# Will this change to a Trainium2 kernel pass its check?

The kernel runs 3 model parts in a row (f5, fnetb, gmlpl) on the 8 cores of one Trainium2 chip. It is written with Tile and Bass and kept as a source tree under src/, which a build step joins into one file. The check builds it, runs it in the instruction-level simulator with the race detector on, and compares the outputs with a reference. The source before the change passes.

## The change

~~~diff
--- a/src/fnetb/config.py
+++ b/src/fnetb/config.py
@@ -4,5 +4,5 @@
 KH = KD // 2
 EPS = 1e-6
 HALF_D = D // 2
-WARM_MIX, WARM_NORM, WARM_END, WARM_STEP, WARM_SHARE, WARM_SPREAD = 26, 16, 12, 5, 4, 6
+WARM_MIX, WARM_NORM, WARM_END, WARM_STEP, WARM_SHARE, WARM_SPREAD = 20, 5, 12, 5, 4, 6
 
--- a/src/fnetb/layer.py
+++ b/src/fnetb/layer.py
@@ -1,13 +1,12 @@
 from src.common.norm import Norm
 from src.common.warm import Pulse, warm
 from src.fnetb import ffn, mix, norm1, partial
-from src.fnetb.config import EPS, WARM_MIX, WARM_NORM, WARM_STEP
+from src.fnetb.config import EPS, WARM_NORM, WARM_STEP
 def mixed(nc, arena, s, f, consts, i):
     x, x_own = f.x[i], (f.xp, f.x2)[i]
     mix.over_features(nc, arena, s, f, x_own, mix.over_tokens(nc, arena, s, f, x))
-    s.up("pe", warm(nc, arena, consts, 4, WARM_MIX))
-    s.keep(x[:, :, :], f.ct[:, :, :, :], f.uT[:, :, :], f.cosd[:, :, :], f.sind[:, :, :], x_own[:, :], f.z[:, :], consts.all[:, :],
-           *arena.banks(*range(8)), by="pe act dve")
+    s.keep(x_own[:, :], f.z[:, :], by="dve")
+    s.keep(x[:, :, :], f.ct[:, :, :, :], f.uT[:, :, :], f.cosd[:, :, :], f.sind[:, :, :], *arena.banks(0, 2, 6), by="pe act dve")
 def fed(nc, arena, s, f, cols, consts, i, stream):
     norm = Norm(nc, s, EPS, f.stats[:, :, :], f.mv[:, :], f.rstd[:, :], consts.minus_half[:, :])
     pulse = Pulse(nc, arena, s, consts, 2, WARM_STEP)
--- a/src/fnetb/norm1.py
+++ b/src/fnetb/norm1.py
@@ -17,7 +17,7 @@
         for c in range(3):
             k, src = 3 * h + c, out[:, c * MINE : (c + 1) * MINE]
             g, b = cols.col(f"g_a{i}", k), cols.col(f"b_a{i}", k)
-            if h == 0:
+            if k < 4:
                 s.wait(nc.vector, turned)
                 marks.append(s.up("dve", nc.vector.tensor_scalar(f.xT[:, k, :], src, g, b, ALU.mult, ALU.add)))
             else:
--- a/src/schedule.py
+++ b/src/schedule.py
@@ -12,6 +12,7 @@
 from src.fnetb import layer as fnet
 from src.fnetb import loads, norm2, tables, vectors
 from src.fnetb.config import WARM_END as FN_WARM_END
+from src.fnetb.config import WARM_MIX as FN_WARM_MIX
 from src.fnetb.config import WARM_SHARE, WARM_SPREAD, WARM_STEP
 from src.fnetb.plan import Buffers as FnetBuffers
 from src.gmlpl import gate, total
@@ -127,6 +128,7 @@
             with open_to(tc, *(r[:, :] for r in f.mixr), *y0, sems=5 if i == 0 else 3, tied=False) as cc:
                 with sections.open(f"mixed{i}", "pe act dve") as s:
                     fnet.mixed(nc, arena, s, f, consts, i)
+                keep_warm(nc, arena, sections, consts, 4, FN_WARM_MIX)
                 to_sibling(tc, cc, [crossed(f.mixr[h], f.mixp[h]) for h in range(2)])
                 if i == 0:
                     to_first(tc, cc, y0_moves(b), 3)
~~~

## Review

Nothing has been printed beyond the diff, which moves warm-up matmuls out of the mixed section, splits and shortens the s.keep list of mixed in layer.py, and shifts one norm1 branch from h == 0 to k < 4. That changes the engine choice in src/fnetb/norm1.py for k equal to 3. Which engine waits, marks and semaphore counts does the full norm1.py use in both branches?

~~~text
$ cat -n src/fnetb/norm1.py | sed -n '1,60p'
1	from concourse import mybir
2	from src.fnetb.config import HALF_D, KD, MINE
3	ALU, ACTF = mybir.AluOpType, mybir.ActivationFunctionType
4	def first_norm(nc, arena, s, f, cols, consts, i, norm):
5	    norm.finish()
6	    norm.bias(f.nbias[:, :])
7	    lo, hi = slice(0, HALF_D), slice(HALF_D, 2 * HALF_D)
8	    scaled = (norm.by_dve(f.zn[:, lo], f.z[:, lo]), norm.by_act(f.zn[:, hi], f.z[:, hi], f.nbias[:, :]))
9	    marks = []
10	    for h in range(2):
11	        s.wait(nc.tensor, scaled[h])
12	        out = arena.bank16(h, 3 * MINE)
13	        for c in range(3):
14	            k = 3 * h + c
15	            last = nc.tensor.transpose(out[:, c * MINE : (c + 1) * MINE], f.zn[:, k * 128 : (k + 1) * 128], consts.eye)
16	        turned = s.up("pe", last)
17	        for c in range(3):
18	            k, src = 3 * h + c, out[:, c * MINE : (c + 1) * MINE]
19	            g, b = cols.col(f"g_a{i}", k), cols.col(f"b_a{i}", k)
20	            if h == 0:
21	                s.wait(nc.vector, turned)
22	                marks.append(s.up("dve", nc.vector.tensor_scalar(f.xT[:, k, :], src, g, b, ALU.mult, ALU.add)))
23	            else:
24	                s.wait(nc.scalar, turned)
25	                marks.append(s.up("act", nc.scalar.activation(f.xT[:, k, :], src, ACTF.Identity, bias=b, scale=g)))
26	    s.wait(nc.gpsimd, *scaled)
27	    s.wait(nc.gpsimd, s.up("pool", nc.gpsimd.tensor_tensor(f.res[:, :], f.zn[:, :], f.ga[:, :], ALU.mult)))
28	    return marks, s.up("pool", nc.gpsimd.tensor_tensor(f.res[:, :], f.res[:, :], f.bab[:, :], ALU.add))
~~~

The diff places keep_warm after the mixed section in src/schedule.py. What do the first lines of schedule.py, including the imports, say about sections and tiles?

~~~text
$ cat -n src/schedule.py | sed -n '1,80p'
1	from concourse import bass, mybir
2	from src.common.arena import F32, Arena, Region
3	from src.common.columns import Columns
4	from src.common.consts import Consts
5	from src.common.exchange import gather_columns, gather_halves, open_to, scatter_columns, scatter_rows, share_tokens, stored_by_first, to_first, to_sibling
6	from src.common.section import Sections
7	from src.common.stream import Stream, chunks
8	from src.common.warm import Pulse, keep_warm
9	from src.f5 import attention, front, modulate, project, tail
10	from src.f5.config import BLOCK, D, WARM_MIX, WARM_MOD
11	from src.f5.plan import Buffers
12	from src.fnetb import layer as fnet
13	from src.fnetb import loads, norm2, tables, vectors
14	from src.fnetb.config import WARM_END as FN_WARM_END
15	from src.fnetb.config import WARM_SHARE, WARM_SPREAD, WARM_STEP
16	from src.fnetb.plan import Buffers as FnetBuffers
17	from src.gmlpl import gate, total
18	from src.gmlpl import norm as gm_norm
19	from src.gmlpl import project as gm_project
20	from src.gmlpl import tables as gm_tables
21	from src.gmlpl.config import MINE, WARM_PARTS
22	from src.gmlpl.plan import Buffers as GmlpBuffers
23	ORDERED = (mybir.EngineType.PE, mybir.EngineType.Activation, mybir.EngineType.DVE, mybir.EngineType.Pool, mybir.EngineType.SP)
24	K = 1024
25	ZONES = dict(ffn=(0, 64 * K), fnet=(64 * K, 54 * K), proj=(118 * K, 16 * K), front=(134 * K, 49 * K), f5=(183 * K, 15 * K + 512), small=(198 * K + 512, 512), const=(199 * K, 5 * K), ct=(204 * K, 2 * K), act=(158 * K, 25 * K))
26	def first_loads(nc, stream, b, early, cols, consts, ins):
27	    x = [(dst, chunks(ins["f5_x"][256 * (2 - i) : 256 * (3 - i), :])) for i, dst in enumerate(b.x.all())]
28	    cs = [(b.cs[:, i, 2 * a : 2 * a + 2, :], chunks(ins["f5_" + n][256 * (2 - a) : 256 * (3 - a), :])) for i, n in enumerate(("cos", "sin")) for a in range(3)]
29	    names = [("b_q", "f5_b_q"), ("b_k", "f5_b_k"), ("b_v", "f5_b_v")] + [(f"{v}_a{i}", f"fnetb_{v}_a{i}") for i in (0, 1) for v in "gb"] + [("g_g", "gmlpl_g_a0"), ("g_b", "gmlpl_b_a0")]
30	    names += [("b_up", "f5_b_up"), ("b_up0", "fnetb_b_m0up"), ("b_up1", "fnetb_b_m1up")]
31	    stream.load([*consts.early(nc), x[0], x[1]])
32	    stream.together([early.load("cond", ins["f5_cond"][0, :]), early.load("b_mod", ins["f5_b_mod"])], nc.scalar)
33	    stream.together(cs)
34	    stream.together([cols.load(name, ins[src]) for name, src in names], nc.scalar)
35	    w_mod = b.w_mod.loads(ins["f5_w_mod"])
36	    stream.load([w_mod[0], x[2], w_mod[1]])
37	    stream.load([(dst[:, :, :], chunks(ins["f5_w_" + n])) for n, dst in (("q", b.wq), ("k", b.wk), ("v", b.wv))])
38	    stream.load(consts.late(nc))
39	def own_rows(b, ins, me):
40	    return [(b.x_own[BLOCK * i : BLOCK * (i + 1), :], ins["f5_x"][bass.ds(me * BLOCK + 256 * (2 - i), BLOCK), :]) for i in range(3)]
41	def crossed(recv, part):
42	    return [(recv[0:64, :], part[64:, :]), (recv[64:, :], part[0:64, :])]
43	def blocks_of(out, rows, n):
44	    return [(out[256 * (n - 1 - k) : 256 * (n - k), :].rearrange("(c i) d -> i c d", i=BLOCK), rows[BLOCK * k : BLOCK * (k + 1), :, :]) for k in range(n)]
45	def y0_moves(b):
46	    return [(lambda r: b.y0_half[:, r, :], b.y[0:64, 384:]), (lambda r: b.y0[:, r, :], b.y[64:, :]), (lambda r: b.y0_rest[:, r, :], b.y_rest[:, :])]
47	def y0_shared(out, x):
48	    late = out[256:, :].rearrange("(b j h i) d -> h b i j d", b=2, j=4, h=2)
49	    return [(late[h, 1 - n][:, :, 0:384], x[64 * h + 32 * n : 64 * h + 32 * n + 32, :, :]) for h in range(2) for n in range(2)]
50	def y0_sent(out, b):
51	    early = [(out[0:256, 0:768].rearrange("(c i) d -> i c d", i=BLOCK), b.y0[:, :, :])]
52	    return early + blocks_of(out[256:, 384:768], b.y0_half, 2) + blocks_of(out[:, 768:], b.y0_rest, 3)
53	def gmlp_loads(stream, g, own, ins, me):
54	    w = ins["gmlpl_w_in0"]
55	    for row in (g.bv, g.bpos, g.bout):
56	        stream.tc.nc.gpsimd.memset(row[:, :], 0.0)
57	    wp = ins["gmlpl_w_pos0"].rearrange("(c u q) t -> u c q t", c=8, u=2)
58	    bp = ins["gmlpl_b_pos0"].rearrange("(c u q) o -> o u c q", c=8, u=2)
59	    stream.together([(g.wp_rows[:, u, :], wp[u]) for u in range(2)])
60	    stream.load([(g.w_v[:, :, :], chunks(w[:, bass.ds(me * MINE + 3072, MINE)])), (g.w_u[:, :, :], chunks(w[:, bass.ds(me * MINE, MINE)]))])
61	    stream.load([(g.bv[0:1, :], ins["gmlpl_b_in0"][bass.ds(me * MINE + 3072, MINE)].unsqueeze(0))])
62	    stream.load([own.load("b_u", ins["gmlpl_b_in0"][bass.ds(me * MINE, MINE)])])
63	    stream.load([(dst[:, :], ins["gmlpl_" + n].partition_broadcast(128)) for n, dst in (("g_s0", g.gs), ("b_s0", g.bs))])
64	    stream.together([(g.bpos[0:1, u * 128 : (u + 1) * 128], bp[:, u]) for u in range(2)])
65	    stream.load([(g.w_out[:, :, :], chunks(ins["gmlpl_w_out0"])), (g.bout[0:1, :], ins["gmlpl_b_out0"].unsqueeze(0))])
66	def run(tc, ins, outs):
67	    nc = tc.nc
68	    ins = {k: v[(slice(None),) * len(v.shape)] for k, v in ins.items()}
69	    outs = [v[:, :] for v in outs]
70	    arena = Arena(nc, 206 * K)
71	    const = Region(*ZONES["const"])
72	    consts = Consts(arena, const)
73	    early = Columns(arena, const, "early", [("cond", 8), ("b_mod", 6)])
74	    parts = [("b_q", 1), ("b_k", 1), ("b_v", 1)] + [(f"{v}_a{i}", 6) for i in (0, 1) for v in "gb"]
75	    cols = Columns(arena, const, "vectors", parts + [("g_g", 8), ("g_b", 8), ("b_up", 16), ("b_up0", 12), ("b_up1", 12)])
76	    own = Columns(arena, const, "own", [("b_u", 3)])
77	    b = Buffers(arena, ZONES)
78	    f = FnetBuffers(arena, ZONES)
79	    g = GmlpBuffers(arena, ZONES, 36 * K)
80	    sections, stream = Sections(tc), Stream(tc)
~~~

schedule.py line 128 opens the mixed section for the engines pe, act and dve, which leaves open how keep and close treat a listed tile and engine. What do keep, up, wait and the section's open and close do in src/common/section.py?

~~~text
$ cat -n src/common/section.py | sed -n '1,80p'
1	from contextlib import contextmanager
2	LINES = ("pe", "act", "dve", "pool", "dma")
3	class Section:
4	    def __init__(self, sems):
5	        self.sems, self.count, self.done, self.kept = sems, dict.fromkeys(sems, 0), {}, []
6	    def up(self, line, ins, *final):
7	        step = 16 if line == "dma" else 1
8	        self.count[line] += step
9	        ins.then_inc(self.sems[line], step)
10	        mark = (self.sems[line], self.count[line])
11	        if final:
12	            self.done.setdefault(mark, []).extend(final)
13	        return mark
14	    def wait(self, engine, *marks):
15	        for mark in marks:
16	            if mark is not None:
17	                engine.wait_ge(*mark)
18	    def at(self, mark, *tensors):
19	        self.done.setdefault(mark, []).extend(tensors)
20	    def keep(self, *tensors, by):
21	        self.kept.append((tensors, by))
22	    def close(self):
23	        for line, n in self.count.items():
24	            if n:
25	                self.done.setdefault((self.sems[line], n), [])
26	        for tensors, by in self.kept:
27	            for line in by.split():
28	                self.done[(self.sems[line], self.count[line])].extend(tensors)
29	class Sections:
30	    def __init__(self, tc):
31	        self.tc, self.turn = tc, dict.fromkeys(LINES, 0)
32	        self.sems = {line: [tc.alloc_semaphore(f"{line}_{i}") for i in range(2)] for line in LINES}
33	    @contextmanager
34	    def open(self, name, lines):
35	        sems = {}
36	        for line in lines.split():
37	            sems[line] = self.sems[line][self.turn[line] % 2]
38	            self.turn[line] += 1
39	        s = Section(sems)
40	        with self.tc.tile_critical(name=name, done=s.done):
41	            yield s
42	            s.close()
~~~

layer.py line 7 calls mix.over_tokens and mix.over_features, whose banks and engines decide whether the shorter list (banks 0, 2, 6) is complete. Which banks, tiles and engines does src/fnetb/mix.py touch?

~~~text
$ cat -n src/fnetb/mix.py | sed -n '1,70p'
1	from src.fnetb import partial
2	from src.fnetb.config import HALF_D, KH, MINE, SLOTS
3	def over_tokens(nc, arena, s, f, x):
4	    marks = []
5	    for k in range(KH):
6	        out = arena.bank(k, 2 * MINE)
7	        for j in range(SLOTS):
8	            last = nc.tensor.matmul(out, x[:, j, k * 128 : (k + 1) * 128], f.ct[:, j, :, :], start=j == 0, stop=j == SLOTS - 1)
9	        done = s.up("pe", last)
10	        if k % 2:
11	            s.wait(nc.vector, done)
12	            marks.append(s.up("dve", nc.vector.tensor_copy(f.uT[:, k, :], out)))
13	        else:
14	            s.wait(nc.scalar, done)
15	            marks.append(s.up("act", nc.scalar.copy(f.uT[:, k, :], out)))
16	    return marks
17	def over_features(nc, arena, s, f, x_own, marks):
18	    for h in range(2):
19	        at = slice(h * HALF_D, (h + 1) * HALF_D)
20	        out = arena.bank(6 + h, HALF_D)
21	        for k in range(KH):
22	            if h == 0:
23	                s.wait(nc.tensor, marks[k])
24	            for part, table in enumerate((f.cosd, f.sind)):
25	                last = nc.tensor.matmul(out, f.uT[:, k, part * MINE : (part + 1) * MINE], table[:, k, at], start=k + part == 0, stop=k == KH - 1 and part == 1)
26	        partial.leave(nc, s, f, h, out, s.up("pe", last), f.mixp, x_own)
~~~

mix.py line 26 hands x_own to partial.leave. Which engines read and write f.z and mixr in src/fnetb/partial.py, and with which waits?

~~~text
$ cat -n src/fnetb/partial.py | sed -n '1,60p'
1	from concourse import mybir
2	from src.fnetb.config import HALF_D
3	ALU = mybir.AluOpType
4	def leave(nc, s, f, h, psum, made, part, add, *waits):
5	    at = slice(h * HALF_D, (h + 1) * HALF_D)
6	    s.wait(nc.scalar, made)
7	    sent = s.up("act", nc.scalar.copy(part[h][:, :], psum), part[h][:, :])
8	    s.wait(nc.vector, sent, *waits)
9	    return s.up("dve", nc.vector.tensor_tensor(f.z[:, at], psum, add[:, at], ALU.add))
10	def arrive(nc, s, f, h, recv, norm, pulse):
11	    at = slice(h * HALF_D, (h + 1) * HALF_D)
12	    added = s.up("dve", nc.vector.tensor_tensor(f.z[:, at], f.z[:, at], recv[h][:, :], ALU.add))
13	    pulse(added)
14	    s.wait(nc.vector, added)
15	    norm.part(h, f.z[:, at])
~~~

layer.py line 10 uses arena.banks and norm1.py line 12 uses arena.bank16, so the bank mapping decides which accesses share a bank. How does src/common/arena.py define banks and bank16?

~~~text
$ cat -n src/common/arena.py | sed -n '1,80p'
1	from concourse import mybir
2	F32, BF16 = mybir.dt.float32, mybir.dt.bfloat16
3	BANK = 512
4	def nbytes(shape, dtype):
5	    n = 4 if dtype == F32 else 2
6	    for s in shape[1:]:
7	        n *= s
8	    return (n + 31) // 32 * 32
9	class Region:
10	    def __init__(self, at, size):
11	        self.at, self.end, self.next = at, at + size, at
12	    def take(self, shape, dtype):
13	        at = self.next
14	        self.next += nbytes(shape, dtype)
15	        assert self.next <= self.end, f"region overflows by {self.next - self.end} bytes"
16	        return at
17	class Arena:
18	    def __init__(self, nc, size):
19	        self.nc = nc
20	        block = nc.alloc_sbuf_tensor("arena", [128, size], mybir.dt.uint8)
21	        self.base, self.size = nc.lookup_mloc(block).addr, size
22	        self.psum = [nc.alloc_psum_tensor(f"banks{i}", [128, 2 * BANK], F32) for i in range(4)]
23	    def place(self, name, at, shape, dtype=BF16):
24	        assert 0 <= at and at + nbytes(shape, dtype) <= self.size, (name, at)
25	        return self.nc.alloc_sbuf_tensor_at(name, list(shape), dtype, offset=self.base + at)
26	    def bank(self, b, cols=BANK, rows=128, at=0):
27	        at += (b % 2) * BANK
28	        return self.psum[b // 2][:rows, at : at + cols]
29	    def bank16(self, b, cols=2 * BANK, rows=128, at=0):
30	        at += (b % 2) * 2 * BANK
31	        return self.psum[b // 2][:, :].bitcast(BF16)[:rows, at : at + cols]
32	    def banks(self, *numbers):
33	        return [self.psum[i][:, :] for i in sorted({b // 2 for b in numbers})]
~~~

The done marks are keyed by semaphore and count in section.py lines 10 to 28, and the rules of tile_critical remain open: what an unlisted tile, or an engine not named in by, means. Which docs pages describe tile_critical and its done marks?

~~~text
$ grep -rnE 'tile_critical|done=|done mark' docs
(library or docs, not printed)
~~~

The grep pointed to docs/trainium-docs/programming-models/02-tile.md lines 118 to 160 for the critical-section rules, and to line 160 for a tensor that is left out. What do lines 112 to 172 say of a listed tile and of a tensor that is left out?

~~~text
$ cat -n docs/trainium-docs/programming-models/02-tile.md | sed -n '112,172p'
(library or docs, not printed)
~~~

For sections with done=, page line 168 asks that a listed tile be finished at its value, and by line 160 the drains stay, and a warning is given, when done= omits a tensor placed with alloc_sbuf_tensor_at. mix.py lines 5 to 26 use banks k below KH and 6 plus h, and leave reads x_own on DVE only in the printed lines. The value of KH has not been printed. What values do D, KD, KH, MINE and SLOTS have in src/fnetb/config.py, and are banks 0, 2 and 6 then enough?

~~~text
$ cat -n src/fnetb/config.py | sed -n '1,10p'
1	T, D, FF, LAYERS = 512, 768, 3072, 2
2	MINE, HALF_FF = 128, FF // 2
3	KD, KF, SLOTS = D // 128, HALF_FF // 128, T // MINE
4	KH = KD // 2
5	EPS = 1e-6
6	HALF_D = D // 2
7	WARM_MIX, WARM_NORM, WARM_END, WARM_STEP, WARM_SHARE, WARM_SPREAD = 26, 16, 12, 5, 4, 6
~~~

config.py gives KH as 3, so banks 0 to 2 and 6 to 7 lie in the pairs 0, 1 and 3 that banks(0, 2, 6) returns. In norm1.py, bank 1 would be read on DVE and ACT. What does lib/concourse/race_detector.pyi say of semaphore waits?

~~~text
$ grep -rnE '[Ss]emaphore|wait|monoton|order' lib/concourse/race_detector.pyi
(library or docs, not printed)
~~~

The race_detector stub names a SemaphoreRace class at line 42 and semaphore updates at line 169. What does the stub say in lines 36 to 100 about which accesses conflict?

~~~text
$ cat -n lib/concourse/race_detector.pyi | sed -n '36,100p'
(library or docs, not printed)
~~~

The stub lines 44 to 49 count reads by two engines of one PSUM bank as a conflict if they fall within one 32-partition quadrant and nothing orders them, and norm1.py would read bank 1 on DVE and ACT. Do the docs exempt reads?

~~~text
$ grep -rnE 'PSUM_COLLISION|PsumBankConflict|PSUM bank.*(two engines|collision|conflict)|two engines.*PSUM' docs
(library or docs, not printed)
~~~

The docs grep showed no exemption for reads: the PSUM page, line 206, says the detector reports different engines that use the same bank and quadrant with no order between them, whichever bytes they touch. In norm1.py that fits bank 1, read by DVE for k = 3 and by ACT for k = 4 and 5. Does the check report this pair?

## Verdict

1. The change moves the warm matmuls out of the mixed section, splits and shortens mixed's keep list, cuts WARM_MIX and WARM_NORM and gives xT column 3 to DVE.
2. Keep lists: config.py and mix.py give banks 0 to 2, 6 and 7; arena.py lines 32 to 33 map banks(0, 2, 6) to their pairs. In mixed, partial.py line 9 is the access to x_own and z, on DVE, so the dve count is a true finishing value. With done=, by line 153 of the Tile page, later code that has a dependency on what the body does with a listed tile is made to wait for the value given for it.
3. PSUM in norm1.py: before, bank 0 was read by DVE and bank 1 by ACT. Now, for h = 1, DVE reads bank 1 for k = 3 and ACT reads it for k = 4 and 5. Both wait only for turned; nothing orders them, and Tile adds no waits between the instructions of a section's body. partial.py line 8 orders such a pair through sent. Within one bank and quadrant the detector counts unordered reads too, whatever the bytes. This weighs most and fires: data race.

Forecast: data race.

## The check

~~~text
tile_stack_f5_fnetb_gmlpl.py: 41 modules, 1417 lines
E   concourse.bass_interp.WorkerRaceCondition: Worker process crashed during simulation: 1 (exit code 1), 3 (exit code 1), 4 (exit code 1), 5 (exit code 1), 6 (exit code 1), 7 (exit code 1), 8 (exit code 1)
E   Worker 1 raised bass_rust.PsumBankConflict: PSUM bank conflict (core 0): DVE READ(banks0) and the earlier Activation READ(banks0) both use PSUM bank 1, partitions 0-31, and nothing orders them: the earlier instruction is Activation instruction #91 and engine DVE is only synchronized with Activation instructions through #89. Two engines may not access one 2048-byte PSUM bank within the same 32-partition quadrant at the same time, reads included and whether or not their bytes overlap (here partitions 0-127 on Activation and 0-127 on DVE): the bank is one single-ported RAM per partition and the hardware does not arbitrate. On trn2 the NEFF runs to completion and NRT reports TRAINIUM_NC_ERROR_TYPE_PSUM_COLLISION (NRT_EXEC_COMPLETED_WITH_ERR, code 1004), a colliding read can return corrupted data and a colliding Activation or DVE write is mostly dropped; measured for every pairing of a PE write, an Activation read or write and a DVE read or write in one block, clean across quadrants and across banks. Order the two with a semaphore wait, or put them on different banks. (neuron-cc's sch
E   Prior Instruction I-2611 : ACT Activation wait:S[pe_0]>=37 out=[dt.bfloat16@timed_kernel/fn_xT_192_set+640:[[768, 128], [1, 128]]] in=[dt.bfloat16@banks0_set+1280:[[2048, 128], [1, 128]], dt.float32@timed_kernel/vectors_cols_104_set+14:[[83, 128], [1, 1]], dt.float32@timed_kernel/vectors_cols_104_set+8:[[83, 128], [1, 1]], 0] func=ActivationFunctionType.Identity  update:S[act_0]++1 layer=timed_kernel
E   Current Instruction I-2607 : DVE TensorScalarPtr wait:S[pe_0]>=37 out=[dt.bfloat16@timed_kernel/fn_xT_192_set+384:[[768, 128], [1, 128]]] in=[dt.bfloat16@banks0_set+1024:[[2048, 128], [1, 128]], dt.float32@timed_kernel/vectors_cols_104_set+6:[[83, 128], [1, 1]], dt.float32@timed_kernel/vectors_cols_104_set+12:[[83, 128], [1, 1]]] op0=AluOpType.mult reverse0=False op1=AluOpType.add reverse1=False apply_transpose=False is_tensor_scalar_addr=False is_scalar_tensor_tensor=False is_tensor_tensor_scan=False negate_second_output=False  update:S[dve_1]++1 layer=timed_kernel
E   Prior READ AP: PhysicalAccessPattern(ap=[[2048, 128], [1, 128]], offset=1280, dtype=dt.bfloat16, dynamic_ap_info=None, memref='banks0', memsetref='banks0_set', shape_register=None, bass_ap=None)
E   Current READ AP: PhysicalAccessPattern(ap=[[2048, 128], [1, 128]], offset=1024, dtype=dt.bfloat16, dynamic_ap_info=None, memref='banks0', memsetref='banks0_set', shape_register=None, bass_ap=None)
E   Prior Instruction Traceback:
E     File "test_sim_stack_f5_fnetb_gmlpl.py", line 1161, in test_tile_stack_f5_fnetb_gmlpl
E       _rtest()
E     File "test_sim_stack_f5_fnetb_gmlpl.py", line 867, in test_tile_stack_f5_fnetb_gmlpl
E       _ret = tile_stack_f5_fnetb_gmlpl_kernel(tc, ins, outs)
E     File "src/main.py:16, in tile_stack_f5_fnetb_gmlpl_kernel
E       schedule__run(tc, ins, outs)
E     File "src/schedule.py:136, in schedule__run
E       fnetb_layer__fed(nc, arena, s, f, cols, consts, i, stream)
E     File "src/fnetb/layer.py:17, in fnetb_layer__fed
E       marks, res = fnetb_norm1__first_norm(nc, arena, s, f, cols, consts, i, norm)
E     File "src/fnetb/norm1.py:25, in fnetb_norm1__first_norm
E       marks.append(s.up("act", nc.scalar.activation(f.xT[:, k, :], src, fnetb_norm1__ACTF.Identity, bias=b, scale=g)))
E   Current Instruction Traceback:
E     File "test_sim_stack_f5_fnetb_gmlpl.py", line 1161, in test_tile_stack_f5_fnetb_gmlpl
E       _rtest()
E     File "test_sim_stack_f5_fnetb_gmlpl.py", line 867, in test_tile_stack_f5_fnetb_gmlpl
E       _ret = tile_stack_f5_fnetb_gmlpl_kernel(tc, ins, outs)
E     File "src/main.py:16, in tile_stack_f5_fnetb_gmlpl_kernel
E       schedule__run(tc, ins, outs)
E     File "src/schedule.py:136, in schedule__run
E       fnetb_layer__fed(nc, arena, s, f, cols, consts, i, stream)
E     File "src/fnetb/layer.py:17, in fnetb_layer__fed
E       marks, res = fnetb_norm1__first_norm(nc, arena, s, f, cols, consts, i, norm)
E     File "src/fnetb/norm1.py:22, in fnetb_norm1__first_norm
E       marks.append(s.up("dve", nc.vector.tensor_scalar(f.xT[:, k, :], src, g, b, fnetb_norm1__ALU.mult, fnetb_norm1__ALU.add)))
E   (The other workers' errors are in this exception's `raised`, and on stderr.)
1 failed
~~~

## Finding the cause

The output answers yes: PsumBankConflict on PSUM bank 1, norm1.py line 22 on DVE against line 25 on ACT, both waiting for pe_0 at 37 or more. Do the worker errors in check.log name the same bank?

~~~text
$ grep -rnE 'Worker [0-9]+ raised|PSUM bank conflict|RaceCondition|keeps the drains|WARNING' check.log
393:E   concourse.bass_interp.WorkerRaceCondition: Worker process crashed during simulation: 1 (exit code 1), 3 (exit code 1), 4 (exit code 1), 5 (exit code 1), 6 (exit code 1), 7 (exit code 1), 8 (exit code 1)
394:E   Worker 1 raised bass_rust.PsumBankConflict: PSUM bank conflict (core 0): DVE READ(banks0) and the earlier Activation READ(banks0) both use PSUM bank 1, partitions 0-31, and nothing orders them: the earlier instruction is Activation instruction #91 and engine DVE is only synchronized with Activation instructions
~~~

The output names bank 1 of banks0 for both reads, so one candidate cure is to give column 3 a bank that ACT does not read at that time. Where in src do bank16 and the fnetb bank calls stand, so that a candidate such as bank 3 can be compared with its other users?

~~~text
$ grep -rnE 'bank16\(|arena\.bank\(' src
src/gmlpl/total.py:7:            out = arena.bank(2 * u + h, 512, rows=16)
src/gmlpl/total.py:13:            out = arena.bank(2 * u + h, 512, rows=16)
src/gmlpl/tables.py:5:    own.turn(nc, s, arena.bank16(bank, own.n, at=512), consts)
src/gmlpl/tables.py:15:    out = arena.bank16(bank, KT * T)
src/gmlpl/project.py:10:                last = nc.tensor.transpose(arena.bank16(pair, 128, at=c * T + u * 128), g.xall[:, u, k * 128 : (k + 1) * 128], consts.eye)
src/gmlpl/project.py:13:            k, src = 2 * pair + c, arena.bank16(pair, T, at=c * T)
src/gmlpl/project.py:24:        out = arena.bank(4 + u, MINE)
src/gmlpl/project.py:37:        out = arena.bank(bank, T)
src/gmlpl/gate.py:7:        out = arena.bank(1 + j, T)
src/gmlpl/gate.py:27:            last = nc.tensor.matmul(arena.bank(1 + j, T), g.vn[:, u, j * 128 : (j + 1) * 128], g.wpS[:, u, :], start=False, stop=u == 1)
src/gmlpl/gate.py:30:                marks.append(s.up("dve", nc.vector.tensor_tensor(g.prod[:, j, :], arena.bank(1 + j, T), g.uT[:, j, :], ALU.mult)))
src/gmlpl/gate.py:37:            out = arena.bank(4 + 2 * u + h, 512)
src/common/warm.py:2:    out = arena.bank(bank, cols, at=at)
src/common/arena.py:29:    def bank16(self, b, cols=2 * BANK, rows=128, at=0):
src/fnetb/norm1.py:12:        out = arena.bank16(h, 3 * MINE)
src/fnetb/mix.py:6:        out = arena.bank(k, 2 * MINE)
src/fnetb/mix.py:20:        out = arena.bank(6 + h, HALF_D)
src/fnetb/tables.py:10:        out = arena.bank16(bank + part, 512)
src/fnetb/vectors.py:15:                last = nc.tensor.matmul(arena.bank(pair + h, HALF_D), consts.ones[:, :], f.rows[:, at : at + HALF_D], start=part == parts[0], stop=part == parts[-1])
src/fnetb/ffn.py:8:        out = arena.bank(2 + g, 3 * MINE)
src/fnetb/ffn.py:24:        out = arena.bank(6 + h, HALF_D)
src/f5/norm2.py:17:        out = arena.bank16(2 + k // 4, OWN, at=(k % 4) * OWN)
src/f5/norm2.py:21:        src = arena.bank16(2 + k // 4, OWN, at=(k % 4) * OWN)
src/f5/project.py:16:        dst, src = by_position(b.hT[:, k, :]), by_row(arena.bank16(k, T))
src/f5/project.py:30:                ins = nc.tensor.matmul(arena.bank(2 * part + h, HALF), (b.wq, b.wk)[part][:, k, :], b.hT[:, k, h * HALF : (h + 1) * HALF], start=k == 0, stop=k == KD - 1)
src/f5/project.py:35:    out = arena.bank(6 + g, 384)
src/f5/project.py:44:    src = arena.bank(6 + g, 384).rearrange("p (i h e) -> p i h e", i=3, h=2)
src/f5/project.py:50:    ins = nc.scalar.activation(dst[:, h * HALF : (h + 1) * HALF], arena.bank(2 * part + h, HALF), ACTF.Identity, bias=cols.col(bias), scale=1.0)
src/f5/project.py:55:    return s.up("pe", nc.tensor.matmul(arena.bank((4, 2)[part] + h, HALF), consts.swap, src[:, h * HALF : (h + 1) * HALF], start=True, stop=True))
src/f5/project.py:59:    return s.up("dve", nc.vector.tensor_tensor(tmp[:, at], arena.bank((4, 2)[part] + h, HALF), b.sinT[:, at], ALU.mult))
src/f5/project.py:79:    gates = modulate.turn_gates(nc, s, b, consts, arena.bank(5, 128, rows=48))
src/f5/front.py:8:    early.turn(nc, s, arena.bank16(0, early.n), consts, consts.ready)
src/f5/front.py:19:    cols.turn(nc, s, arena.bank16(2, cols.n), consts)
src/f5/front.py:20:    outs = [arena.bank(bank, 6, at=384) for bank in (0, 1)]
src/f5/rope.py:18:        out = arena.bank16(6 + t, T)
src/f5/attention.py:19:        out = self.arena.bank(2 * (m % 2), T)
src/f5/attention.py:28:        line = self.arena.bank(7, HALF)[row : row + 1, :]
src/f5/attention.py:39:        out = self.arena.bank(4 + w % 2, HALF)
src/f5/attention.py:50:        out = self.arena.bank(6, 3 * (E + 1))
src/f5/attention.py:65:        out = self.arena.bank16(7, HALF)
(45 lines in all)
~~~

The one worker error printed, that of core 0, names PSUM bank 1, and inside fed bank 3 appears next in ffn.py line 8 for g = 1. Does the check pass when the transpose for k = 3 goes to bank 3, so that DVE and ACT read different banks?

PsumBankConflict names a DVE read of PSUM bank 1 (norm1.py line 22) that is not ordered with an ACT read of that bank (line 25). The line that set it off is "if k < 4". For h = 1 the three transposes land in arena.bank16(1, 3 * MINE), and DVE now reads column k = 3 there while ACT reads k = 4 and 5. Both engines wait for the same mark turned (pe_0 at 37 in the message), and neither waits for the other. With "if h == 0", DVE read bank 0 and ACT read bank 1. The patch gives k = 3 bank 3. In ffn.up the first matmul group waits for marks[3] before g = 1 writes that bank, and the s.keep of fed in layer.py lists all banks.

~~~diff
--- a/src/fnetb/norm1.py
+++ b/src/fnetb/norm1.py
@@ -9,13 +9,13 @@
     marks = []
     for h in range(2):
         s.wait(nc.tensor, scaled[h])
-        out = arena.bank16(h, 3 * MINE)
+        out = [arena.bank16(3 if 3 * h + c == 3 else h, MINE, at=c * MINE) for c in range(3)]
         for c in range(3):
             k = 3 * h + c
-            last = nc.tensor.transpose(out[:, c * MINE : (c + 1) * MINE], f.zn[:, k * 128 : (k + 1) * 128], consts.eye)
+            last = nc.tensor.transpose(out[c], f.zn[:, k * 128 : (k + 1) * 128], consts.eye)
         turned = s.up("pe", last)
         for c in range(3):
-            k, src = 3 * h + c, out[:, c * MINE : (c + 1) * MINE]
+            k, src = 3 * h + c, out[c]
             g, b = cols.col(f"g_a{i}", k), cols.col(f"b_a{i}", k)
             if k < 4:
                 s.wait(nc.vector, turned)
~~~

The check likely passes. DVE reads bank 0 and bank 3, ACT reads bank 1, and turned covers all three transposes of h = 1. PE waits for marks[3] before ffn.up writes bank 3, so no PSUM conflict should remain, and the four-to-two split between DVE and ACT stays.

~~~text
tile_stack_f5_fnetb_gmlpl.py: 41 modules, 1417 lines
Relative error of output 0 in the simulator: 2.490e-03
Relative error of output 1 in the simulator: 4.617e-03
Relative error of output 2 in the simulator: 6.159e-03
1 passed
~~~

The fix was run again with one part left out at a time (lines of the changed kernel):
- src/fnetb/norm1.py:12: needed; without it: E   AssertionError: matmul output partition dimension mismatch: expected 128 (lhsT free dimension), but got 384
- src/fnetb/norm1.py:15: needed; without it: E   TypeError: list indices must be integers or slices, not tuple
- src/fnetb/norm1.py:18: needed; without it: E   TypeError: list indices must be integers or slices, not tuple

## Why

In src/fnetb/norm1.py the new condition k < 4 moves column k = 3 to DVE, while ACT keeps columns 4 and 5. For h = 1 all three transposes lay in PSUM bank 1. The DVE and ACT reads both waited for pe_0 at 37 or more, and neither waited for the other; the run reported PsumBankConflict for lines 22 and 25. With the k = 3 transpose in bank 3 and the rest of the change kept, the check passed. The leave-one-out runs stopped on Python errors, so they isolate nothing about the banks.

To carry away: in norm1.py, DVE and ACT reads of bank 1 failed when both waited for the same PE mark and neither for the other, while reads of different banks there held, as did same-bank reads in partial.py's leave, where DVE waits for ACT's mark sent.

Read before the verdict: src/fnetb/norm1.py:1-60, src/schedule.py:1-80, src/common/section.py:1-80, src/fnetb/mix.py:1-70, src/fnetb/partial.py:1-60, src/common/arena.py:1-80, docs/trainium-docs/programming-models/02-tile.md:112-172, src/fnetb/config.py:1-10, lib/concourse/race_detector.pyi:36-100.
